# Will this change to a Trainium2 kernel pass its check?

The kernel runs 3 model parts in a row (fnetl, yuan, dsdec) on the 8 cores of one Trainium2 chip. It is written with Tile and Bass and kept as a source tree under src/, which a build step joins into one file. The check builds it, runs it in the instruction-level simulator with the race detector on, and compares the outputs with a reference. The source before the change passes.

## The change

~~~diff
--- a/src/common/kit.py
+++ b/src/common/kit.py
@@ -11,7 +11,8 @@
         self.act = Line(tc, nc.scalar, "act")
         self.dve = Line(tc, nc.vector, "dve")
         self.pool = Line(tc, nc.gpsimd, "pool")
-        self.lines = (self.pe, self.act, self.dve, self.pool)
+        self.sp = Line(tc, nc.sync, "sp")
+        self.lines = (self.pe, self.act, self.dve, self.pool, self.sp)
         self.arena = Arena(nc)
         self.stream = Stream(tc)
         self.exchange = Exchange(tc)
@@ -23,4 +24,10 @@
             ins = nc.tensor.matmul(self.arena.bank(bank, 256), zero[:, :128], zero[:], start=True, stop=True)
         self.pe.tick(ins)
         s.ends(self.pe, zero)
+    def arrived(self, name):
+        with self.section(f"arrived_{name}") as s:
+            place = self.arena[name]
+            self.sp.tick(self.nc.sync.keepalive_nop([self.nc.sync.lower_ap(place[:])]))
+            s.last()
+            s.ends(self.sp, place)
 
--- a/src/dsdec/stage_ffn.py
+++ b/src/dsdec/stage_ffn.py
@@ -9,7 +9,6 @@
     with kit.section("dsdec_ffn") as s:
         ident, total = a["CB"][:, :128], a.bank(0, KD * B)
         nc.tensor.matmul(total, ident, a["X3T"][:], start=True, stop=False)
-        kit.warm(s, 4, 3)
         dve.tick(zero_tail(nc.vector, a["HID3"]))
         for r in range(8):
             ins = nc.tensor.matmul(total, ident, a["GO"][:, r, :], start=False, stop=r == 7)
--- a/src/schedule.py
+++ b/src/schedule.py
@@ -44,10 +44,11 @@
     prepare.turn_angles(kit, 0)
     prepare.zero_short_block(kit)
     stage_attention.run(kit)
-    store(kit, kit.outs[0][:, :].rearrange("(r p) f -> p r f", r=8), a["Y0G"][:])
     scatter_parts(kit)
     yuan_norm.run(kit)
     gather_halves(kit, "H2T", gather(a["LNR"][:, 80:120], a["RATE"][:]))
+    kit.arrived("IN0")
+    store(kit, kit.outs[0][:, :].rearrange("(r p) f -> p r f", r=8), a["Y0G"][:])
     yuan_ffn.run(kit)
     last_rows = [gather(a["P24"][:, part].rearrange("p m t -> p (m t)"), a[f"GX{part}"][:]) for part in range(2)]
     rows = [scatter(a[f"OUT{part}"][:], a[f"IN{part}"][:]) for part in range(2)]
--- a/src/yuan/stage_ffn.py
+++ b/src/yuan/stage_ffn.py
@@ -48,7 +48,6 @@
         s.ends(act, a["GT"])
         s.ends(dve, *a.get("GT", "RATE"))
         s.ends(pe, *a.get("IN0", "IN1", "WG", "WU"))
-        kit.stream.feed(10.8, after=(pe, full))
         nc.scalar.preload_act_table_set(norm.TABLES)
         def product(blocks, outs):
             for m, out in zip(blocks, outs):
~~~

## Review

The change adds a sync-engine line to the kit, a wait named arrived on IN0, moves the store of Y0G, and drops one kit.warm and one stream.feed. Inside src/schedule.py the store moves past scatter_parts, yuan_norm and gather_halves. What is the full order of stages, stores and gathers there?

~~~text
$ cat -n src/schedule.py | sed -n '1,80p'
1	from concourse import mybir
2	from src.common.exchange import gather, scatter, scatter_rows, scatter_tokens, to_root
3	from src.common.kit import Kit
4	from src.dsdec import config as dsdec_config
5	from src.dsdec import loads as dsdec_loads
6	from src.dsdec import stage_attend, stage_cache, stage_enter, stage_out, stage_queries
7	from src.dsdec import stage_ffn as dsdec_ffn
8	from src.dsdec import stage_finish as dsdec_finish
9	from src.fnetl import config as fnetl_config
10	from src.fnetl import loads as fnetl_loads
11	from src.fnetl import stage_ffn, stage_norm, stage_rows
12	from src.yuan import config as yuan_config
13	from src.yuan import loads as yuan_loads
14	from src.yuan import prepare, stage_attention, stage_finish
15	from src.yuan import stage_ffn as yuan_ffn
16	from src.yuan import stage_norm as yuan_norm
17	def spec():
18	    return {**fnetl_config.SPEC, **yuan_config.SPEC, **dsdec_config.SPEC}
19	def flat(t):
20	    return t[:].rearrange("p m t -> p (m t)")
21	def run(tc, ins, outs):
22	    kit = Kit(tc, ins, outs)
23	    kit.stream.plan(fnetl_loads.plan(kit), yuan_loads.plan(kit), dsdec_loads.plan(kit))
24	    fnetl(kit)
25	    yuan(kit)
26	    dsdec(kit)
27	    assert not kit.stream.pending, kit.stream.pending[0].key
28	def gather_halves(kit, name, *more):
29	    kit.exchange.send(*(gather(flat(kit.arena[f"{name}{part}"]), kit.arena[f"IN{part}"][:]) for part in range(2)), *more)
30	def scatter_parts(kit):
31	    kit.exchange.send(*(scatter(kit.arena[f"OUT{part}"][:], kit.arena[f"IN{part}"][:]) for part in range(2)))
32	def store(kit, out, rows):
33	    for _ in kit.exchange.on_root([mybir.EngineType.SP]):
34	        kit.nc.sync.dma_start(out, rows)
35	def fnetl(kit):
36	    stage_rows.run(kit, kit.nc.scalar.partition_id())
37	    gather_halves(kit, "X1B")
38	    stage_ffn.run(kit)
39	    scatter_parts(kit)
40	    stage_norm.run(kit)
41	def yuan(kit):
42	    a, send = kit.arena, kit.exchange.send
43	    send(gather(flat(a["ZN"]), a["GZ"][:]), to_root(a["Y0R"][:80, :], a["Y0G"][:], lambda r: a["Y0G"][:, r, :]))
44	    prepare.turn_angles(kit, 0)
45	    prepare.zero_short_block(kit)
46	    stage_attention.run(kit)
47	    store(kit, kit.outs[0][:, :].rearrange("(r p) f -> p r f", r=8), a["Y0G"][:])
48	    scatter_parts(kit)
49	    yuan_norm.run(kit)
50	    gather_halves(kit, "H2T", gather(a["LNR"][:, 80:120], a["RATE"][:]))
51	    yuan_ffn.run(kit)
52	    last_rows = [gather(a["P24"][:, part].rearrange("p m t -> p (m t)"), a[f"GX{part}"][:]) for part in range(2)]
53	    rows = [scatter(a[f"OUT{part}"][:], a[f"IN{part}"][:]) for part in range(2)]
54	    send(*last_rows, *rows)
55	def dsdec(kit):
56	    nc, a, send = kit.nc, kit.arena, kit.exchange.send
57	    stage_cache.prepare_weights(kit)
58	    stage_cache.turn_sequence(kit, 1)
59	    stage_enter.run(kit)
60	    stage_queries.run(kit)
61	    send(scatter_tokens(a["QS"][:], a["GQ"][:]))
62	    stage_cache.turn_sequence(kit, 2)
63	    stage_attend.run(kit)
64	    send(*(scatter_rows(a["CTX"][32 * b : 32 * b + 16, :], a["GC"][8 * b : 8 * b + 8]) for b in range(3)))
65	    stage_finish.run(kit, 0)
66	    stage_out.run(kit)
67	    y1 = a["Y1G"]
68	    rows = [to_root(a[f"Y1R{h}"][:40, :], y1[:], lambda r, h=h: y1[:, r, h, :]) for h in range(2)]
69	    send(gather(flat(a["OS"]), a["GO"][:]), rows[0])
70	    stage_finish.run(kit, 1)
71	    dsdec_ffn.run(kit)
72	    last = [to_root(flat(a[f"FS{part}"]), a[f"IN{part}"][:], lambda r, part=part: a[f"IN{part}"][:, r, 0:192]) for part in range(2)]
73	    send(rows[1], *last)
74	    store(kit, kit.outs[1][:, :].rearrange("(r p) (h f) -> p r h f", r=8, h=2), y1[:])
75	    dsdec_finish.run(kit)
76	    for part in range(2):
77	        cols = slice(1024 * part, 1024 * part + 1024)
78	        nc.sync.dma_start(kit.outs[2][:, cols], a[f"Y2R{part}"][:24, :])
~~~

The file names below src are not yet known beyond those in the diff and the imports. Which files make up the source tree of the kernel?

~~~text
$ wc -l src/*
    1 src/NAME
  206 src/build.py
   33 src/common/arena.py
   60 src/common/constants.py
   24 src/common/evacuate.py
   52 src/common/exchange.py
   13 src/common/fold.py
   25 src/common/kit.py
   12 src/common/layout.py
   13 src/common/lines.py
   45 src/common/norm.py
  141 src/common/plan.py
   32 src/common/section.py
   50 src/common/stream.py
   24 src/dsdec/config.py
   30 src/dsdec/loads.py
   42 src/dsdec/new_token.py
   22 src/dsdec/small_norm.py
  116 src/dsdec/stage_attend.py
   51 src/dsdec/stage_cache.py
   20 src/dsdec/stage_enter.py
   65 src/dsdec/stage_ffn.py
   24 src/dsdec/stage_finish.py
   31 src/dsdec/stage_out.py
   50 src/dsdec/stage_queries.py
   13 src/fnetl/config.py
   66 src/fnetl/dft.py
   17 src/fnetl/loads.py
   95 src/fnetl/stage_ffn.py
   41 src/fnetl/stage_norm.py
   31 src/fnetl/stage_rows.py
    5 src/main.py
   78 src/schedule.py
  124 src/yuan/attend.py
   20 src/yuan/config.py
   20 src/yuan/enter.py
   24 src/yuan/loads.py
   44 src/yuan/prepare.py
   57 src/yuan/project.py
   25 src/yuan/stage_attention.py
   81 src/yuan/stage_ffn.py
   22 src/yuan/stage_finish.py
   41 src/yuan/stage_norm.py
 1986 total
~~~

schedule.py lines 21-78 give the full order; the tree has 43 files. What does the exchange do in send and on_root, and which engines and semaphores does it use?

~~~text
$ cat -n src/common/exchange.py | sed -n '1,52p'
1	from typing import NamedTuple
2	from concourse import mybir
3	from concourse.libnrt import PhysicalAddress, get_dma_mask_from_physical, logical_to_physical_core_id
4	CORES = [list(range(8))]
5	ARMS = 128
6	class Part(NamedTuple):
7	    src: object
8	    dst: object
9	    form: dict
10	    slot: object = None
11	def gather(src, dst):
12	    return Part(src, dst, dict(repeat="R p f -> S p R f"))
13	def scatter(src, dst):
14	    return Part(src, dst, dict(rearrange="R p S f -> S p R f"))
15	def scatter_tokens(src, dst):
16	    return Part(src, dst, dict(rearrange="R (S b) c -> S (b R) c"))
17	def scatter_rows(src, dst):
18	    return Part(src, dst, dict(rearrange="R (S h) c -> S R h c"))
19	def to_root(src, dst, slot):
20	    return Part(src, dst, {}, slot)
21	class Exchange:
22	    def __init__(self, tc):
23	        self.tc = tc
24	    def send(self, *parts):
25	        outs = [part.dst for part in parts]
26	        with self.tc.collective(replica_groups=CORES, shared_outs=outs, sems=len(outs)) as cc:
27	            waits = []
28	            for part, arrived in zip(parts, cc.sems):
29	                if part.slot:
30	                    self._to_root(cc, arrived, part)
31	                else:
32	                    waits.append((part, arrived, cc.remote_dma_broadcast_einops(part.dst, part.src, remote_sem=arrived, **part.form)))
33	            for part, arrived, step in waits:
34	                cc.wait_inc(arrived, step, acquire=[part.dst])
35	        self.tc.no_sync_barrier()
36	    def _to_root(self, cc, arrived, part):
37	        for arm in self.tc.SwitchCoreId([mybir.EngineType.Pool], n=ARMS):
38	            rank, root = place_of(arm)
39	            engines = get_dma_mask_from_physical(int(arm), root.phys)
40	            cc.remote_dma(part.slot(rank), part.src, remote_sem=arrived, pid=root.pnc, routing_id=root.rid, dma_engine_mask=engines)
41	            if rank == 0:
42	                cc.wait_inc(arrived, sum(masks_to_root(arm)), acquire=[part.dst])
43	    def on_root(self, engines):
44	        for arm in self.tc.SwitchCoreId(engines, n=ARMS):
45	            if place_of(arm)[0] == 0:
46	                yield arm
47	def place_of(arm):
48	    rank = arm.logical % 8
49	    return rank, PhysicalAddress.from_phys(logical_to_physical_core_id(arm.logical - rank, arm.node_id_4))
50	def masks_to_root(arm):
51	    cores = [logical_to_physical_core_id(arm.logical + r, arm.node_id_4) for r in range(8)]
52	    return [get_dma_mask_from_physical(core, int(arm)).bit_count() for core in cores]
~~~

exchange.py lines 24-45 show that send opens a collective, waits per part on its own semaphore, and ends in a no-sync barrier; on_root switches on the core id. What do section, last and ends do in section.py?

~~~text
$ cat -n src/common/section.py | sed -n '1,32p'
1	class Section:
2	    def __init__(self, kit, name):
3	        self.kit, self.done = kit, {}
4	        self.guard = kit.tc.tile_critical(name=name, done=self.done)
5	    def __enter__(self):
6	        for line in self.kit.lines:
7	            line.n = 0
8	        self.kit.arena.touched.clear()
9	        self.kit.arena.used.clear()
10	        self.kit.stream.enter(self)
11	        self.guard.__enter__()
12	        return self
13	    def ends(self, line, *tensors):
14	        self.at(line.sem, line.n, tensors)
15	    def ends_all(self, *lines):
16	        for line in lines:
17	            self.ends(line, *(self.kit.arena.banks[i] for i in sorted(self.kit.arena.touched)))
18	    def at(self, sem, value, tensors):
19	        self.done.setdefault((sem, value), []).extend(t[:] for t in tensors)
20	    def last(self):
21	        for line in self.kit.lines:
22	            if line.n:
23	                line.chain()
24	                line.tick(line.engine.nop())
25	                self.at(line.sem, line.n, ())
26	    def __exit__(self, *exc):
27	        listed = {t.name for tensors in self.done.values() for t in tensors}
28	        missing = {name for name in self.kit.arena.used if self.kit.arena.placed[name].name not in listed}
29	        assert exc[0] or not missing, f"done= leaves out {sorted(missing)}: the section would drain"
30	        for line in self.kit.lines:
31	            assert exc[0] or not line.n or (line.sem, line.n) in self.done, "last() is missing"
32	        return self.guard.__exit__(*exc)
~~~

The change drops a kit.stream.feed(10.8) in yuan/stage_ffn.py, and the schedule asserts at line 27 that nothing stays pending. What does feed issue in stream.py, on which engine, and who issues what is not fed?

~~~text
$ cat -n src/common/stream.py | sed -n '1,50p'
1	from collections import namedtuple
2	RING = 12
3	Load = namedtuple("Load", "key target dst src")
4	Ticket = namedtuple("Ticket", "section sem value")
5	def kilobytes(load):
6	    return load.dst.free_nbytes() / 1024
7	class Stream:
8	    def __init__(self, tc):
9	        self.nc = tc.nc
10	        self.sems = [tc.alloc_semaphore(f"stream_{i}") for i in range(RING)]
11	        self.counts = [0] * RING
12	        self.turn = 0
13	        self.section = None
14	        self.pending, self.tickets = [], {}
15	        self.side, self.side_count = tc.alloc_semaphore("stream_side"), 0
16	    def enter(self, section):
17	        self.section, self.counts, self.side_count = section, [0] * RING, 0
18	    def plan(self, *lists):
19	        for loads in lists:
20	            self.pending += loads
21	    def feed(self, size=None, *, until=None, after=None):
22	        if after:
23	            after[0].hold(self.nc.sync, after[1])
24	        if until:
25	            size = sum(map(kilobytes, self.pending[: 1 + max(i for i, x in enumerate(self.pending) if x.key == until)]))
26	        while self.pending and size >= kilobytes(self.pending[0]) - 0.01:
27	            load = self.pending.pop(0)
28	            size -= kilobytes(load)
29	            self.start(load)
30	    def aside(self, engine, loads):
31	        for load in loads:
32	            engine.dma_start(load.dst, load.src).then_inc(self.side, 16)
33	        self.side_count += 16 * len(loads)
34	        for load in loads:
35	            self.section.at(self.side, self.side_count, (load.target,))
36	            self.tickets[load.key] = [Ticket(self.section, self.side, self.side_count)]
37	    def start(self, load):
38	        engine = self.nc.sync
39	        i = self.turn % RING
40	        self.turn += 1
41	        if self.counts[i]:
42	            engine.wait_ge(self.sems[i], self.counts[i])
43	        engine.dma_start(load.dst, load.src).then_inc(self.sems[i], 16)
44	        self.counts[i] += 16
45	        self.section.at(self.sems[i], self.counts[i], (load.target,))
46	        self.tickets.setdefault(load.key, []).append(Ticket(self.section, self.sems[i], self.counts[i]))
47	    def hold(self, engine, *keys):
48	        for ticket in (t for key in keys for t in self.tickets[key]):
49	            if ticket.section is self.section:
50	                engine.wait_ge(ticket.sem, ticket.value)
~~~

stream.py lines 21-46 show that feed pops loads in order onto the sync queue and that a skipped amount stays pending. Where do Y0G, IN0 and the stream targets lie in src/common/plan.py, and who shares those bytes?

~~~text
$ cat -n src/common/plan.py | sed -n '1,80p'
1	from concourse import mybir
2	bf, f32 = mybir.dt.bfloat16, mybir.dt.float32
3	REGIONS = {
4	    "K": 7552,
5	    "A": 44032,
6	    "B": 32768,
7	    "C": 24576,
8	    "D": 16384,
9	    "F": 27648,
10	    "H": 12288,
11	    "OUT": 10240,
12	    "IN": 10240,
13	    "W1": 2560,
14	    "W2": 6144,
15	    "W6": 4864,
16	    "W7": 1280,
17	    "W8": 1280,
18	    "W9": 1664,
19	    "W11": 4096,
20	    "W12": 768,
21	    "W13": 2304,
22	}
23	PLACES = {
24	    "CB": ("K", 0, (128, 640), bf),
25	    "ONES_B": ("K", 1280, (128, 128), bf),
26	    "IDF": ("K", 1536, (128, 128), f32),
27	    "VECB": ("K", 2048, (128, 108), bf),
28	    "YGA": ("K", 2272, (128, 16), f32),
29	    "EPS": ("K", 2336, (128, 1), f32),
30	    "TURN3": ("K", 2368, (128, 2), bf),
31	    "COS2": ("K", 2400, (128, 320), bf),
32	    "SIN2": ("K", 3040, (128, 320), bf),
33	    "M3": ("K", 3680, (128, 128), bf),
34	    "STAT": ("K", 4064, (128, 64), f32),
35	    "LNR": ("K", 4320, (128, 160), f32),
36	    "GCR": ("K", 4960, (3, 512), bf),
37	    "QP": ("K", 5984, (128, 5, 3, 32), bf),
38	    "MASK": ("K", 7488, (128, 1), f32),
39	    "ZERO": ("K", 6976, (128, 256), bf),
40	    "X": ("A", 0, (128, 5, 1024), bf),
41	    "CD": ("A", 10240, (128, 8, 1024), bf),
42	    "SD": ("A", 26624, (128, 8, 1024), bf),
43	    "CT": ("C", 0, (128, 2, 640), bf),
44	    "X1R": ("C", 0, (128, 8, 80), f32),
45	    "CTT": ("C", 2560, (128, 5, 160), bf),
46	    "PT": ("C", 4160, (128, 8, 2, 80), bf),
47	    "XO": ("C", 6720, (128, 1024), bf),
48	    "TABF": ("C", 8768, (128, 512), f32),
49	    "VECR": ("C", 10816, (128, 128), bf),
50	    "CSN": ("C", 11584, (128, 2, 3, 128), bf),
51	    "Y0R": ("C", 13120, (128, 1024), bf),
52	    "H1": ("C", 15360, (128, 4, 640), bf),
53	    "WU1": ("D", 0, (128, 8, 512), bf),
54	    "WD1": ("D", 8192, (128, 4, 1024), bf),
55	    "FOLD": ("H", 0, (128, 4, 256), bf),
56	    "VS": ("W1", 0, (128, 8, 80), f32),
57	    "CV": ("W2", 0, (128, 8, 80), f32),
58	    "SQ": ("W2", 2560, (128, 8, 80), bf),
59	    "X1B0": ("W2", 3840, (128, 4, 80), bf),
60	    "X1B1": ("W2", 4480, (128, 4, 80), bf),
61	    "VB": ("W7", 0, (128, 8, 80), bf),
62	    "Y0T": ("W8", 0, (128, 8, 80), bf),
63	    "Y0G": ("F", 0, (80, 8, 1024), bf),
64	    "OUT0": ("OUT", 0, (128, 8, 320), bf),
65	    "OUT1": ("OUT", 5120, (128, 8, 320), bf),
66	    "IN0": ("IN", 0, (128, 8, 320), bf),
67	    "IN1": ("IN", 5120, (128, 8, 320), bf),
68	    "WG": ("A", 0, (128, 16, 688), bf),
69	    "WU": ("A", 22016, (128, 16, 688), bf),
70	    "WQ": ("B", 0, (128, 16, 256), bf),
71	    "WK": ("B", 8192, (128, 16, 256), bf),
72	    "WV": ("B", 16384, (128, 16, 256), bf),
73	    "WO": ("B", 24576, (128, 2, 2048), bf),
74	    "WDN": ("C", 0, (128, 6, 2048), bf),
75	    "ZN": ("W12", 0, (128, 8, 40), bf),
76	    "GZ": ("IN", 0, (128, 8, 320), bf),
77	    "GZC": ("IN", 5120, (128, 8, 320), bf),
78	    "PTT": ("D", 0, (128, 2, 3, 320), bf),
79	    "V": ("D", 3840, (128, 3, 256), bf),
80	    "P": ("D", 5376, (128, 2, 3, 320), bf),
~~~

The plan goes on past line 80. What do lines 81-141 of src/common/plan.py hold?

~~~text
$ cat -n src/common/plan.py | sed -n '81,141p'
81	    "QK": ("D", 9216, (128, 4, 320), bf),
82	    "AB": ("D", 11776, (128, 2, 2, 320), bf),
83	    "MIX": ("D", 14336, (128, 2, 320), bf),
84	    "X2": ("W1", 0, (128, 16, 40), f32),
85	    "GT": ("W2", 0, (128, 2, 2, 320), bf),
86	    "RATE": ("W7", 0, (128, 8, 40), f32),
87	    "SQ2": ("W2", 2560, (128, 16, 40), bf),
88	    "H2T0": ("W2", 3840, (128, 8, 40), bf),
89	    "H2T1": ("W2", 4480, (128, 8, 40), bf),
90	    "HID": ("W6", 0, (128, 6, 320), bf),
91	    "SG": ("W9", 0, (128, 2, 320), bf),
92	    "Y1T0": ("W8", 0, (128, 8, 40), bf),
93	    "Y1T1": ("W8", 640, (128, 8, 40), bf),
94	    "Y1G": ("B", 0, (40, 8, 2, 1024), bf),
95	    "Y1R0": ("W11", 0, (128, 1024), bf),
96	    "Y1R1": ("W11", 2048, (128, 1024), bf),
97	    "XM": ("W11", 0, (128, 16, 24), bf),
98	    "P24": ("W7", 0, (128, 2, 8, 24), bf),
99	    "WG3": ("A", 0, (128, 16, 684), bf),
100	    "WU3": ("A", 21888, (128, 16, 684), bf),
101	    "LATT": ("B", 0, (128, 4, 3, 1024), bf),
102	    "ROTT": ("B", 24576, (128, 3, 1024), bf),
103	    "WQ3": ("D", 0, (128, 16, 384), bf),
104	    "WKV": ("D", 12288, (128, 16, 72), bf),
105	    "LAT": ("F", 0, (128, 3, 8, 512), bf),
106	    "ROT": ("F", 24576, (128, 3, 8, 64), bf),
107	    "WUK": ("H", 0, (128, 4, 256), bf),
108	    "WUV": ("H", 2048, (128, 4, 256), bf),
109	    "WUKT": ("B", 30720, (128, 2, 512), bf),
110	    "WO3": ("H", 4096, (128, 2, 2048), bf),
111	    "GX0": ("W2", 0, (128, 8, 192), bf),
112	    "GX1": ("W2", 3072, (128, 8, 192), bf),
113	    "X3T": ("W12", 0, (128, 16, 24), bf),
114	    "GO": ("OUT", 0, (128, 8, 384), bf),
115	    "X4": ("W1", 0, (128, 16, 24), f32),
116	    "DR": ("W2", 0, (128, 576), f32),
117	    "SQ3": ("W2", 2560, (128, 16, 24), bf),
118	    "H3T": ("W2", 3840, (128, 16, 24), bf),
119	    "PR": ("W6", 0, (128, 1040), bf),
120	    "PRT": ("W6", 2080, (128, 9, 96), bf),
121	    "CTX": ("W6", 3808, (128, 512), bf),
122	    "OS": ("W7", 0, (128, 16, 24), bf),
123	    "Y2T": ("W8", 0, (128, 16, 24), bf),
124	    "SG3": ("W9", 0, (128, 6, 24), bf),
125	    "GT3": ("W2", 0, (128, 2, 6, 24), f32),
126	    "FS0": ("W9", 576, (128, 8, 24), bf),
127	    "FS1": ("W9", 960, (128, 8, 24), bf),
128	    "HID3": ("W9", 1344, (128, 6, 24), bf),
129	    "Y2R0": ("W11", 0, (128, 1024), bf),
130	    "Y2R1": ("W11", 2048, (128, 1024), bf),
131	    "QS": ("OUT", 0, (24, 1224), bf),
132	    "GQ": ("OUT", 2464, (24, 1224), bf),
133	    "KT": ("W13", 0, (128, 3), bf),
134	    "GC": ("OUT", 6144, (24, 2, 512), bf),
135	    "GCT": ("W13", 1152, (128, 2, 4, 24), bf),
136	    "QB": ("W13", 1920, (128, 4, 24), bf),
137	    "MX3": ("W13", 2112, (128, 2, 24), bf),
138	    "LNT": ("W13", 2208, (128, 5, 3), bf),
139	    "PD": ("W13", 2240, (128, 3), bf),
140	    "LNB": ("D", 14592, (128, 512), bf),
141	}
~~~

plan.py lines 63 and 105 put Y0G and LAT at the same start of region F. Hazards: a LAT load over the unsaved Y0G, a moved ticket, a starved queue, the sp counts, the removed warm. In which order does dsdec/loads.py list its loads?

~~~text
$ cat -n src/dsdec/loads.py | sed -n '1,30p'
1	from src.common import layout
2	from src.common.stream import Load
3	from src.dsdec.config import HID, KC, MINE, TILES
4	def cache(kit):
5	    a, ins, out = kit.arena, kit.ins, []
6	    for b in range(MINE):
7	        whole = ins["dsdec_lat_past"][b].rearrange("(p t) c -> p t c", t=TILES)
8	        out += [Load("LAT", a["LAT"], a["LAT"][:, b, t : t + 4], whole[:, t : t + 4]) for t in (0, 4)]
9	    rot = ins["dsdec_rot_past"][:, :, :].rearrange("b (p t) c -> p b t c", t=TILES)
10	    return out + [Load("ROT", a["ROT"], a["ROT"][:], rot)]
11	def angles(kit):
12	    t, out = kit.arena["TURN3"], []
13	    for c, name in enumerate(("dsdec_cos", "dsdec_sin")):
14	        out += [Load("TURN3", t, t[32 * h : 32 * h + 32, c : c + 1], kit.ins[name][:, :].rearrange("o e -> e o")) for h in range(2)]
15	    return out
16	def latent(kit, place, name):
17	    return Load(place, kit.arena[place], kit.arena[place][:], kit.ins[name][:, :, :].rearrange("(k p) h e -> p k (h e)", k=KC))
18	def plan(kit):
19	    a, ins, out = kit.arena, kit.ins, angles(kit) + cache(kit)
20	    out += [latent(kit, "WUK", "dsdec_w_uk"), latent(kit, "WUV", "dsdec_w_uv")]
21	    out += layout.load(kit, "WQ3", "dsdec_w_q") + layout.load(kit, "WKV", "dsdec_w_kv")
22	    out.append(Load("GCR", a["GCR"], a["GCR"][:, :], ins["dsdec_g_c"][:].unsqueeze(0).to_broadcast([3, 512])))
23	    src = ins["dsdec_w_o"]
24	    out += [Load("WO3", a["WO3"], a["WO3"][:, h, :], src[128 * h : 128 * h + 128, :]) for h in range(2)]
25	    gate, up = layout.load(kit, "WG3", "dsdec_w_gate", 4), layout.load(kit, "WU3", "dsdec_w_up", 4)
26	    for pair in zip(gate, up):
27	        out += pair
28	    wd, src = a["WDN"], ins["dsdec_w_down"]
29	    out += [Load("WD3", wd, wd[:, k, :], src[128 * k : 128 * k + 128, :]) for k in range(5)]
30	    return out + [Load("WD3", wd, wd[: HID - 640, 5, :], src[640:HID, :])]
~~~

The order of the dsdec loads is one side; the places that feed them and wait on them are the other. Where in src does a stage call stream feed, hold, aside or touch the sync engine?

~~~text
$ grep -rnE 'stream\.|nc\.sync|warm\(|\.lines|EngineType' src
src/schedule.py:23:    kit.stream.plan(fnetl_loads.plan(kit), yuan_loads.plan(kit), dsdec_loads.plan(kit))
src/schedule.py:27:    assert not kit.stream.pending, kit.stream.pending[0].key
src/schedule.py:33:    for _ in kit.exchange.on_root([mybir.EngineType.SP]):
src/schedule.py:34:        kit.nc.sync.dma_start(out, rows)
src/schedule.py:78:        nc.sync.dma_start(kit.outs[2][:, cols], a[f"Y2R{part}"][:24, :])
src/common/section.py:6:        for line in self.kit.lines:
src/common/section.py:10:        self.kit.stream.enter(self)
src/common/section.py:21:        for line in self.kit.lines:
src/common/section.py:30:        for line in self.kit.lines:
src/common/kit.py:3:from src.common.lines import Line
src/common/kit.py:14:        self.lines = (self.pe, self.act, self.dve, self.pool)
src/common/kit.py:20:    def warm(self, s, bank, microseconds):
src/common/stream.py:23:            after[0].hold(self.nc.sync, after[1])
src/common/stream.py:38:        engine = self.nc.sync
src/common/constants.py:42:    kit.stream.aside(engine, loads + extra)
src/common/constants.py:44:    nc, dve, a, hold = kit.nc, kit.dve, kit.arena, kit.stream.hold
src/common/constants.py:53:    kit.stream.hold(nc.tensor, "VECR")
src/common/exchange.py:37:        for arm in self.tc.SwitchCoreId([mybir.EngineType.Pool], n=ARMS):
src/fnetl/stage_rows.py:14:        kit.stream.feed(until="WD1")
src/fnetl/stage_ffn.py:82:        kit.warm(s, BIAS_BANK - 1, 5)
src/fnetl/stage_ffn.py:83:        kit.stream.feed(until="WV", after=(pe, 3))
src/fnetl/dft.py:7:    nc, a, pe, act, dve, hold = kit.nc, kit.arena, kit.pe, kit.act, kit.dve, kit.stream.hold
src/fnetl/stage_norm.py:13:        kit.warm(s, 3, 5)
src/fnetl/stage_norm.py:15:        kit.stream.feed(until="WO", after=(pe, full[1]))
src/dsdec/stage_enter.py:17:        kit.stream.feed(32.5, after=(pe, pe.n))
src/dsdec/stage_ffn.py:12:        kit.warm(s, 4, 3)
src/dsdec/stage_ffn.py:34:                pe.hold(nc.sync)
src/dsdec/stage_finish.py:7:        kit.warm(s, 4, 2)
src/dsdec/stage_attend.py:99:        kit.stream.feed(until="WD3", after=(pe, pe.n))
src/yuan/stage_ffn.py:13:        kit.warm(s, 7, 5)
src/yuan/stage_ffn.py:30:                kit.stream.feed(until="WO3", after=(pe, pe.tick(ins)))
src/yuan/stage_ffn.py:51:        kit.stream.feed(10.8, after=(pe, full))
src/yuan/stage_ffn.py:74:        kit.stream.hold(nc.tensor, "WDN")
src/yuan/stage_attention.py:8:        kit.warm(s, 7, 5)
src/yuan/stage_attention.py:10:        kit.stream.feed(until="WU", after=(pe, 2))
src/yuan/prepare.py:17:                kit.stream.hold(nc.scalar, place)
src/yuan/stage_norm.py:13:        kit.warm(s, 4, 5)
src/yuan/attend.py:106:    kit.warm(s, 5, 1)
src/yuan/attend.py:111:    kit.warm(s, 0, 0.6)
src/yuan/attend.py:118:    kit.warm(s, 0, 0.6)
(41 lines in all)
~~~

The removed warm sits in dsdec/stage_ffn.py near line 12, and its tick raises the pe count. What do the later lines of that section hold and end on the pe line, bank 4 and ZERO?

~~~text
$ cat -n src/dsdec/stage_ffn.py | sed -n '1,65p'
1	from concourse import mybir
2	from src.common import norm
3	from src.common.layout import cols, zero_tail
4	from src.dsdec import small_norm
5	from src.dsdec.config import B, FT, KD
6	ACTF, MULT = mybir.ActivationFunctionType, mybir.AluOpType.mult
7	def run(kit):
8	    nc, a, pe, act, dve = kit.nc, kit.arena, kit.pe, kit.act, kit.dve
9	    with kit.section("dsdec_ffn") as s:
10	        ident, total = a["CB"][:, :128], a.bank(0, KD * B)
11	        nc.tensor.matmul(total, ident, a["X3T"][:], start=True, stop=False)
12	        kit.warm(s, 4, 3)
13	        dve.tick(zero_tail(nc.vector, a["HID3"]))
14	        for r in range(8):
15	            ins = nc.tensor.matmul(total, ident, a["GO"][:, r, :], start=False, stop=r == 7)
16	        x4 = total.rearrange("p (m t) -> p m t", m=KD)
17	        pe.hold(nc.vector, pe.tick(ins))
18	        scaled = small_norm.scaled(kit, s, x4, "dsdec_g_m")
19	        dve.hold(nc.scalar, scaled)
20	        dve.hold(nc.tensor, scaled)
21	        gates, ups = ([a.bank(bank, 3 * B).rearrange("p (m t) -> p m t", m=3) for bank in banks] for banks in ((1, 6), (2, 7)))
22	        tail, full = FT[5][1], []
23	        for m, (first, count) in enumerate(FT):
24	            at = 64 if count == tail else 0
25	            outs = (gates[m // 3][:count, m % 3, :], "WG3"), (ups[m // 3][at : at + count, m % 3, :], "WU3")
26	            for k in range(KD):
27	                for out, name in outs:
28	                    ins = nc.tensor.matmul(out, a[name][:, k, first : first + count], a["H3T"][:, k, :], start=k == 0, stop=k == KD - 1)
29	            if m == 0:
30	                known, rate = small_norm.rate(kit, x4, a.bank(5, B))
31	                nc.scalar.preload_act_table(ACTF.Silu)
32	                act.hold(nc.vector, known)
33	                dve.tick(nc.vector.tensor_copy(a["X4"][:], x4))
34	                pe.hold(nc.sync)
35	            if m % 3 == 2:
36	                full.append(pe.tick(ins))
37	        dve.chain()
38	        for half, rows, at, m in ((0, 128, 0, slice(0, 3)), (1, 128, 0, slice(0, 2)), (1, tail, 64, slice(2, 3))):
39	            pe.hold(nc.vector, full[half])
40	            blocks, count = slice(m.start + 3 * half, m.stop + 3 * half), m.stop - m.start
41	            gate, up, gated = a["GT3"][:rows, 0, blocks, :], a["GT3"][:rows, 1, blocks, :], a["SG3"][:rows, blocks, :]
42	            over = norm.over(rate[:rows], count)
43	            dve.hold(nc.scalar, dve.tick(nc.vector.tensor_tensor(gate, gates[half][:rows, m, :], over, MULT)))
44	            dve.tick(nc.vector.tensor_tensor(up, ups[half][at : at + rows, m, :], over, MULT))
45	            act.hold(nc.vector, act.tick(nc.scalar.activation(gated, gate, ACTF.Silu)))
46	            dve.chain()
47	            made = dve.tick(nc.vector.tensor_tensor(a["HID3"][:rows, blocks, :], gated, up, MULT))
48	        s.ends(pe, a["H3T"])
49	        dve.hold(nc.tensor, made)
50	        for part in range(2):
51	            out = a.bank(3 + part, KD // 2 * B).rearrange("p (m t) -> p m t", m=KD // 2)
52	            for m in range(KD // 2):
53	                for k in range(len(FT)):
54	                    w = a["WDN"][:, k, cols(KD // 2 * part + m)]
55	                    ins = nc.tensor.matmul(out[:, m, :], w, a["HID3"][:, k, :], start=k == 0, stop=k == len(FT) - 1)
56	            line, engine = (act, nc.scalar) if part else (dve, nc.vector)
57	            copy = nc.scalar.copy if part else nc.vector.tensor_copy
58	            pe.hold(engine, pe.tick(ins))
59	            line.tick(copy(a[f"FS{part}"][:], out))
60	            s.ends(line, a[f"FS{part}"])
61	        s.last()
62	        s.ends(pe, *a.get("X3T", "GO", "CB", "SQ3", "ONES_B", "WG3", "WU3", "HID3", "WDN"))
63	        s.ends(act, *a.get("SQ3", "LNR", "EPS", "SG3", "GT3"))
64	        s.ends(dve, *a.get("X4", "H3T", "LNR", "VECB", "SG3", "GT3", "HID3"))
65	        s.ends_all(pe, act, dve)
~~~

dsdec/stage_ffn.py line 62 still ends pe work after line 12 goes, and stage_enter.py line 17 feeds the pair that line 51 of yuan/stage_ffn.py fed. Next comes how Tile orders sections; the pages may state the rules of critical sections. What do the docs say about tile_critical, its done argument and a keepalive nop?

~~~text
$ grep -rnE 'tile_critical|keepalive|done=|no_sync_barrier' docs
(library or docs, not printed)
~~~

grep pointed to 02-tile.md for the critical sections. What do these lines require of a section with done, of its entry, its body engines, and of earlier instructions it waits on?

~~~text
$ cat -n docs/trainium-docs/programming-models/02-tile.md | sed -n '116,184p'
(library or docs, not printed)
~~~

02-tile.md lines 135-178 treat sections with done, aliased placements at section edges, and the counts of listed semaphores. Open: lowering of the SP nop and the semaphore budget. Does the changed kernel pass the check?

## Verdict

1. The change adds a line on SP with an arrived section on IN0, moves the Y0G store behind gather_halves, drops the feed of 10.8 and one warm.
2. Y0G and LAT share F (plan.py 63, 105). LAT is loaded by the feed until WO3 at yuan/stage_ffn.py 30, still traced after the store. 02-tile.md 151-154 orders aliases at section edges, so the overwrite waits.
3. IN0: wait_inc acquires it (exchange.py 34), so the nop waits for arrivals. s.last() raises the sp count to 2 and s.ends lists IN0 there, so the later scatter at schedule.py 53 likely waits.
4. Dropped feed: the first WG3/WU3 pair stays pending; stage_enter.py 17 takes three pairs of 10.69 KB, stage_attend.py 99 takes the rest until WD3, so the assertion at schedule.py 27 holds. WG and WU are listed at pe in yuan/stage_ffn.py 50; WG3 and WU3 alias them and wait. dsdec_ffn reads them later.
5. Dropped warm: dsdec/stage_ffn.py takes its counts from pe.tick; bank 4 is touched again at line 51, so no fixed count breaks.
6. SP blocking: the arrivals need no later SP work on the lines read, so no cycle was found.
7. Still open: lowering of keepalive_nop with an increment on SP, semaphore budget, reuse of the Y0G slot before the late store. These weigh little; the likely outcome is a pass.

Forecast: passes.

## The check

~~~text
tile_stack_fnetl_yuan_dsdec.py: 41 modules, 1828 lines
Relative error of output 0 in the simulator: 2.731e-03
Relative error of output 1 in the simulator: 6.372e-03
Relative error of output 2 in the simulator: 7.368e-03
1 passed
~~~

## What the pass rests on

The run printed 1 passed and errors of at most 7.368e-03, so the answer passes holds, without a reason. The place of the Y0G store ahead of the LAT loads looks decisive. Which exact lines of src/schedule.py now hold arrived, the store and yuan_ffn.run?

~~~text
$ cat -n src/schedule.py | sed -n '41,56p'
41	def yuan(kit):
42	    a, send = kit.arena, kit.exchange.send
43	    send(gather(flat(a["ZN"]), a["GZ"][:]), to_root(a["Y0R"][:80, :], a["Y0G"][:], lambda r: a["Y0G"][:, r, :]))
44	    prepare.turn_angles(kit, 0)
45	    prepare.zero_short_block(kit)
46	    stage_attention.run(kit)
47	    scatter_parts(kit)
48	    yuan_norm.run(kit)
49	    gather_halves(kit, "H2T", gather(a["LNR"][:, 80:120], a["RATE"][:]))
50	    kit.arrived("IN0")
51	    store(kit, kit.outs[0][:, :].rearrange("(r p) f -> p r f", r=8), a["Y0G"][:])
52	    yuan_ffn.run(kit)
53	    last_rows = [gather(a["P24"][:, part].rearrange("p m t -> p (m t)"), a[f"GX{part}"][:]) for part in range(2)]
54	    rows = [scatter(a[f"OUT{part}"][:], a[f"IN{part}"][:]) for part in range(2)]
55	    send(*last_rows, *rows)
56	def dsdec(kit):
~~~

src/schedule.py lines 50-52 hold arrived, the store and yuan_ffn.run in that order. The feed until WO3 in yuan_ffn includes the LAT loads, and LAT covers the region F bytes that Y0G occupies. Does the run report a read of Y0G bytes last written through LAT when the store is traced one line later?

The safety of the late store rests on its traced place ahead of yuan_ffn.run at src/schedule.py line 52. That order makes Tile treat LAT, which src/common/plan.py line 105 places on the bytes of Y0G from line 63, as the later writer, so the LAT loads wait for the store to read Y0G. With the two lines exchanged, Tile should order the store behind the LAT loads instead, and the root core should then read cache data through Y0G and fail as a bad read.

~~~diff
--- a/src/schedule.py
+++ b/src/schedule.py
@@ -48,8 +48,8 @@
     yuan_norm.run(kit)
     gather_halves(kit, "H2T", gather(a["LNR"][:, 80:120], a["RATE"][:]))
     kit.arrived("IN0")
+    yuan_ffn.run(kit)
     store(kit, kit.outs[0][:, :].rearrange("(r p) f -> p r f", r=8), a["Y0G"][:])
-    yuan_ffn.run(kit)
     last_rows = [gather(a["P24"][:, part].rearrange("p m t -> p (m t)"), a[f"GX{part}"][:]) for part in range(2)]
     rows = [scatter(a[f"OUT{part}"][:], a[f"IN{part}"][:]) for part in range(2)]
     send(*last_rows, *rows)
~~~

Bad read on worker 1, the root core: the store's DMA reads Y0G at bytes last written through LAT, with a message of the kind "potentially conflicting with". No deadlock and no data race is expected.

~~~text
tile_stack_fnetl_yuan_dsdec.py: 41 modules, 1828 lines
E   concourse.bass_interp.WorkerFailure: Worker process crashed during simulation: 1 (exit code 1)
E   Worker 1 raised RuntimeError: Attempt to read data for sbuf tensor timed_kernel/Y0G_1096 (id: 65) accessed memory that's potentially conflicting with
E     - timed_kernel/LAT_111 (debug: Some(OpDebugInfo(OpDebugInfoData { op_name: None, tensorizer_id: None, filename: Some("tile_stack_fnetl_yuan_dsdec.py"), lineno: Some(224), bass_funcname: Some("common_arena__Arena.__getitem__"), kernel_name: Some("test_tile_stack_fnetl_yuan_dsdec:timed_kernel"), 
E    [len(self.mem_ids) = 123]
E   caused by RuntimeError: in instruction I-2378: OpDebugInfo(OpDebugInfoData { op_name: None, tensorizer_id: None, filename: Some("tile_stack_fnetl_yuan_dsdec.py"), lineno: Some(1777), bass_funcname: Some("schedule__store"), kernel_name: Some("test_tile_stack_fnetl_yuan_dsdec:timed_kernel"), 
1 failed
~~~

## Why

In src/common/plan.py, Y0G and LAT both start at offset 0 of region F, and the feed until WO3 in src/yuan/stage_ffn.py starts the LAT loads. The changed src/schedule.py still traces the store of Y0G ahead of yuan_ffn.run. Per 02-tile.md, tensors that alloc_sbuf_tensor_at placed on shared bytes under different names are aliases; outside a section's body and at its edges, Tile orders their accesses as if they overlapped in a single tensor. With the two lines exchanged, worker 1 failed in the store: its read of Y0G conflicted with LAT. That run bears out the traced order; it does not isolate the wait itself, the arrived section, or the removed feed and warm.

In these runs, the store of Y0G held when traced before the section that loads LAT over its bytes, and failed when traced after it.

Read before the verdict: src/schedule.py:1-80, src/common/exchange.py:1-52, src/common/section.py:1-32, src/common/stream.py:1-50, src/common/plan.py:1-80, src/common/plan.py:81-141, src/dsdec/loads.py:1-30, src/dsdec/stage_ffn.py:1-65, docs/trainium-docs/programming-models/02-tile.md:116-184.
